# Will this change to a Trainium2 kernel pass its check?

The kernel runs 3 model parts in a row (whispd, granmoe, helium) on the 8 cores of one Trainium2 chip. It is written with Tile and Bass and kept as a source tree under src/, which a build step joins into one file. The check builds it, runs it in the instruction-level simulator with the race detector on, and compares the outputs with a reference. The source before the change passes.

## The change

~~~diff
--- a/src/common/exchange.py
+++ b/src/common/exchange.py
@@ -13,6 +13,11 @@
         inc = self.cc.remote_dma_broadcast_einops(dst, src, remote_sem=sems[ARRIVED], local_sem=sems[SENT], **pattern)
         own = self.k.nc.gpsimd.remote_dma_broadcast_local_sem_inc
         self.k.marks[name] = self.cc.wait_inc(sems[SENT], own, acquire_for_writing=[src], block_collective=True)
+        if name in ("mix1", "mix2", "low", "tokens"):
+            for i in range(7):
+                self.cc.wait_inc(sems[ARRIVED], 2, block_collective=True)
+            self.cc.wait_inc(sems[ARRIVED], 2, acquire=[dst], block_collective=True)
+            return
         self.cc.wait_inc(sems[ARRIVED], inc, acquire=[dst], block_collective=hold)
     def gather(self, name, src, pattern, hold=False):
         self.broadcast(name, src, hold, repeat=pattern)
--- a/src/whispd/loads.py
+++ b/src/whispd/loads.py
@@ -13,7 +13,7 @@
 def loads(k):
     w = {n: k.ins[f"whispd_w_{n}"] for n in ("q", "k", "v", "o", "ck", "cv")}
     x, mem = k.ins["whispd_x"], rows(k.ins["whispd_mem"])
-    inward, qk, _ = VECTORS
+    inward, qk, later = VECTORS
     yield Load("x2", x[:2 * LOW, :].rearrange("(i t) d -> t i d", i=2), slice(0, LOW))
     yield Load("x2", x[2 * LOW:, :].rearrange("(i t) d -> t i d", i=2), slice(LOW, HALF))
     yield from vectors.loads(k, inward)
@@ -31,8 +31,8 @@
     yield row(k, "cv")
     for part, src in zip("AB", heads(w["o"])):
         yield Load(f"wo{part}", src)
+    yield from vectors.loads(k, later)
 def second(k):
-    yield from vectors.loads(k, VECTORS[2])
     yield Load("wcq", rows(k.ins["whispd_w_cq"]))
     yield row(k, "co")
     for part, src in zip("AB", heads(k.ins["whispd_w_co"])):
~~~

## Review

The diff replaces one wait on sems[ARRIVED] in src/common/exchange.py by eight waits of 2 for mix1, mix2, low and tokens, and moves the loads of VECTORS[2] from second to loads. Starting from the first hunk: how does this file allocate the semaphores, compute inc, and use hold and block_collective?

~~~text
$ cat -n src/common/exchange.py | sed -n '1,60p'
1	from contextlib import contextmanager
2	from concourse import bass, mybir
3	from concourse.replica_groups import get_hbm_peer
4	from src.common.dt import GROUP
5	ARRIVED, SENT = range(2)
6	class Exchange:
7	    def __init__(self, k, cc, dsts):
8	        self.k, self.cc, self.dsts = k, cc, dsts
9	    def meet(self):
10	        self.cc.wait_entry_barrier(synchronizes=self.dsts)
11	    def broadcast(self, name, src, hold=False, **pattern):
12	        [dst], sems = self.dsts, self.cc.sems
13	        inc = self.cc.remote_dma_broadcast_einops(dst, src, remote_sem=sems[ARRIVED], local_sem=sems[SENT], **pattern)
14	        own = self.k.nc.gpsimd.remote_dma_broadcast_local_sem_inc
15	        self.k.marks[name] = self.cc.wait_inc(sems[SENT], own, acquire_for_writing=[src], block_collective=True)
16	        self.cc.wait_inc(sems[ARRIVED], inc, acquire=[dst], block_collective=hold)
17	    def gather(self, name, src, pattern, hold=False):
18	        self.broadcast(name, src, hold, repeat=pattern)
19	    def scatter(self, name, src, pattern, hold=False):
20	        self.broadcast(name, src, hold, rearrange=pattern)
21	    def to_pair(self, srcs, dsts, engines, turn):
22	        sems = self.cc.sems[2 * turn:2 * turn + 2]
23	        for arm in self.k.tc.SwitchCoreId([mybir.EngineType.Pool], n=128):
24	            peer = get_hbm_peer(arm.pa)
25	            self.cc.remote_dma_fused([
26	                bass.RemoteDMATransfer(
27	                    dma_engine_mask=mask & peer.peer_dma_mask,
28	                    srcs=[src],
29	                    dsts=[bass.Dst(dst, rid=peer.peer_routing_id, pnc=peer.peer_pid, write_sem=sems[ARRIVED].sem)],
30	                )
31	                for dst, src, mask in zip(dsts, srcs, engines, strict=True)
32	            ], local_sem=sems[SENT])
33	        self.cc.wait_inc(sems[ARRIVED], sum(e.bit_count() for e in engines), acquire=dsts)
34	    def pair_sent(self, name, srcs, engines, turn):
35	        n = sum(e.bit_count() for e in engines)
36	        self.k.marks[name] = self.cc.wait_inc(self.cc.sems[2 * turn + SENT], n, acquire_for_writing=srcs, block_collective=True)
37	@contextmanager
38	def opened(k, *dsts, stream=None, sends=1):
39	    with k.tc.collective(replica_groups=GROUP, shared_outs=list(dsts), sems=2 * sends, stream=stream) as cc:
40	        yield Exchange(k, cc, list(dsts))
~~~

The file shows a collective opened at lines 37-40 with 2 * sends semaphores, inc coming from remote_dma_broadcast_einops at line 13, and hold passed only into block_collective at line 16. From opened, gather and scatter: which calls in src/ use the names mix1, mix2, low and tokens, with which stream, pattern and hold, and where are the marks used?

~~~text
$ grep -rnE 'opened\(|\.(gather|scatter|broadcast|meet)\(|marks|hold=|"(mix1|mix2|low|tokens)"' src
src/schedule.py:49:    for m in ("mix1", "mix2"):
src/schedule.py:53:    with opened(k, k["rx1"][:]) as x:
src/schedule.py:60:        x.gather("mix1", k["mix1"][:], "R p a t -> S p R a t")
src/schedule.py:75:    with opened(k, k["rx2"][:]) as x:
src/schedule.py:85:        x.gather("mix2", k["mix2"][:], "R p a t -> S p R a t")
src/schedule.py:90:    with opened(k, k["rx3"][:]) as x:
src/schedule.py:105:        x.gather("low", k["part"][:].rearrange("p c t -> p (c t)"), "R p n -> S p R n")
src/schedule.py:106:    with opened(k, k["rx3b"][:], stream="side") as x:
src/schedule.py:107:        x.gather("high", k["partb"][:].rearrange("p c t -> p (c t)"), "R p n -> S p R n")
src/schedule.py:112:    with opened(k, *keys[1], *values[1], stream="pair", sends=2) as pair:
src/schedule.py:118:        pair.meet()
src/schedule.py:123:    with opened(k, k["rx5"][:]) as x:
src/schedule.py:130:        x.gather("tokens", k["y5"][:].rearrange("p c t -> p (c t)"), "R p n -> S p R n", hold=True)
src/schedule.py:131:    with opened(k, k["rx6"][:], stream="side") as x:
src/schedule.py:132:        x.scatter("parts", k["yb"][:], "R (S t) d -> S (R t) d")
src/schedule.py:144:    with opened(k, k["rx8"][:]) as x:
src/schedule.py:148:        x.gather("heads", k["hmix"][:], "R p n -> S p R n")
src/schedule.py:149:    with opened(k, k["rx7"][:], stream="side") as x:
src/schedule.py:151:        x.gather("rows", k["y16"][:], "R t d -> S (R t) d")
src/schedule.py:155:    with opened(k, k["rx9"][:]) as x:
src/schedule.py:158:        x.gather("out", k["hy"][:], "R b c -> S b R c")
src/common/ctx.py:8:        self.marks = {}
src/common/stream.py:24:                if one.mark not in k.marks:
src/common/stream.py:26:                self.held = k.marks[one.mark]
src/common/exchange.py:11:    def broadcast(self, name, src, hold=False, **pattern):
src/common/exchange.py:15:        self.k.marks[name] = self.cc.wait_inc(sems[SENT], own, acquire_for_writing=[src], block_collective=True)
src/common/exchange.py:17:    def gather(self, name, src, pattern, hold=False):
src/common/exchange.py:18:        self.broadcast(name, src, hold, repeat=pattern)
src/common/exchange.py:19:    def scatter(self, name, src, pattern, hold=False):
src/common/exchange.py:20:        self.broadcast(name, src, hold, rearrange=pattern)
src/common/exchange.py:36:        self.k.marks[name] = self.cc.wait_inc(self.cc.sems[2 * turn + SENT], n, acquire_for_writing=srcs, block_collective=True)
src/common/exchange.py:38:def opened(k, *dsts, stream=None, sends=1):
src/whispd/cross_attn.py:25:                k.marks.setdefault("keys", mm)
src/whispd/cross_attn.py:51:    turn(k, k["mix2"], k["mixn2"], (0, 2))
src/whispd/plan.py:19:    Buf("mix1", (128, 2, HALF), BF16, "w_in", "w_mix1"),
src/whispd/plan.py:41:    Buf("mix2", (128, 2, HALF), BF16, "w_in", "w_mix2"),
src/whispd/enter.py:24:        k.marks.setdefault("x", norms.row_stats(k, x[:, i, :], 2, st))
src/whispd/self_attn.py:46:    turn(k, k["mix1"], k["mixn1"], (3, 2))
~~~

The grep shows that mix1 (line 60), mix2 (85), low (105) and tokens (130) of src/schedule.py each gather inside an opened collective, and that src/common/stream.py line 24 checks marks. From these lines: what do the collective blocks contain, and where do the load streams loads and second of the diff run?

~~~text
$ cat -n src/schedule.py | sed -n '1,80p'
1	from concourse.mybir import EngineType
2	from src.common import consts, ids, norms, stream, vectors, warm
3	from src.common.background import Background
4	from src.common.dt import ACT
5	from src.common.exchange import opened
6	from src.common.stream import Gate
7	from src.granmoe import config as gconfig, enter as genter, experts, loads as gloads, plan as gplan, result as gresult, select
8	from src.helium import attn, config as hconfig, enter as henter, loads as hloads, out as hout, past, plan as hplan, qkv as hqkv, rope
9	from src.whispd import config as wconfig, cross_attn, enter, ffn, loads as wloads, masks, memory, plan, qkv, result, self_attn
10	from src.whispd.config import LOW
11	from src.whispd.out_proj import Out
12	STAGES = ["w_in", "w_qkv", "w_self", "w_mix1", "w_out1", "w_cq", "w_cross", "w_mix2", "w_out2", "w_up", "w_down", "w_sum",
13	          "g_in", "g_exp", "g_mix", "h_in", "h_qkv", "h_attn", "h_mix", "h_out", "end"]
14	GROUPS = [*wconfig.VECTORS, *hconfig.VECTORS]
15	SHARDS = {**wconfig.SHARDS, **gconfig.SHARDS, **hconfig.SHARDS}
16	def bufs():
17	    small = [*consts.bufs("w_in", "end"), *ids.bufs("w_in", "end"), *vectors.bufs(GROUPS, "w_in", "h_in")]
18	    return [*small, *plan.BUFS, *gplan.BUFS, *hplan.BUFS]
19	def loads(k):
20	    yield from wloads.loads(k)
21	    yield Gate("keys")
22	    yield from wloads.second(k)
23	    for group in hconfig.VECTORS:
24	        yield from vectors.loads(k, group)
25	    yield from gloads.gates(k)
26	    yield from hloads.trig(k)
27	    yield from gloads.loads(k, "g0 u0 [mix2] d0 g1 u1 d1 g2 u2 [low] d2 g3 u3 d3")
28	    yield from hloads.past(k, "k")
29	    yield from hloads.weights(k, "qkv")
30	    yield from hloads.past(k, "v")
31	    yield from hloads.weights(k, "o")
32	def setup(k):
33	    k.ids = ids.Ids(k.nc)
34	    k.vec = vectors.Vectors(k, GROUPS)
35	    k.stream = stream.Stream(k, loads(k))
36	    k.stage("w_in")
37	    k.nc.scalar.preload_act_table_set(norms.TABLES)
38	    consts.make(k)
39	    ids.load(k)
40	    k.vec.widen(wconfig.VECTORS[0])
41	def late_setup(k):
42	    g = k.nc.gpsimd
43	    masks.run(k)
44	    qkv.clear_queries(k, "q")
45	    g.memset(k["kB"][64:, :], 0.0)
46	    qkv.set_ones(k, k["v1"])
47	    g.memset(k["pT1"][:, :, 96:], 0.0)
48	    qkv.set_ones(k, k["cv0"])
49	    for m in ("mix1", "mix2"):
50	        g.memset(k[m][64:, 1, :], 0.0)
51	    memory.twice(k)
52	def self_attention(k, bg):
53	    with opened(k, k["rx1"][:]) as x:
54	        late_setup(k)
55	        k.stage("w_qkv")
56	        qkv.run(k)
57	        k.stage("w_self")
58	        self_attn.run(k, bg)
59	        k.stage("w_mix1")
60	        x.gather("mix1", k["mix1"][:], "R p a t -> S p R a t")
61	def cross_attention(k, bg, pair, keys, values):
62	    bg.step(6)
63	    pair.to_pair(*keys, memory.ENGINES, 0)
64	    pair.pair_sent("keys", keys[0], memory.ENGINES, 0)
65	    qkv.clear_queries(k, "cq")
66	    k.nc.gpsimd.memset(k["pT2"][:, :, 96:], 0.0)
67	    def fill():
68	        k.vec.widen(wconfig.VECTORS[2], 6)
69	        bg.drain()
70	        pair.to_pair(*values, memory.ENGINES, 1)
71	        pair.pair_sent("values", values[0], memory.ENGINES, 1)
72	    k.stage("w_out1")
73	    out = Out(k, "bo_row")
74	    out.run("rx1", "woA", "woB", enter.own_rows(k), "x_1", "h2", "h2T", "whispd_g_c", "whispd_b_c", fill)
75	    with opened(k, k["rx2"][:]) as x:
76	        k.stage("w_cq")
77	        ffn.constants(k)
78	        cross_attn.queries(k)
79	        k.stage("w_cross")
80	        rope.prepare(k)
~~~

Marks are set in src/common/exchange.py lines 15 and 36, src/whispd/cross_attn.py line 25 and src/whispd/enter.py line 24, and are read in src/common/stream.py lines 24 and 26. The waits that the diff adds call the library's wait_inc with a literal 2 in place of inc. Where does lib/ define wait_inc, remote_dma_broadcast_einops and remote_dma_broadcast_local_sem_inc?

~~~text
$ grep -rnE 'def wait_inc|def remote_dma_broadcast|remote_dma_broadcast_(local|remote)_sem_inc|block_collective' lib/concourse
(library or docs, not printed)
~~~

The schedule shows k.vec.widen(VECTORS[2], 6) in fill at line 68 and Gate("keys") ahead of second at line 21; the grep in lib/ led to tile.py line 727 for wait_inc. How does wait_inc treat a partial wait, an executing wait, and the absence of acquire?

~~~text
$ cat -n lib/concourse/tile.py | sed -n '727,806p'
(library or docs, not printed)
~~~

tile.py lines 727-782 say that a wait executing on Pool holds later sends of its collective, and that accesses which this core makes afterwards to a buffer in acquire wait for the arrivals. The eight waits announce 8 * 2 = 16. The earlier grep named bass.py lines 811-855: what inc does the broadcast return for a group of 8, and does it include the own copy?

~~~text
$ cat -n lib/concourse/bass.py | sed -n '811,880p'
(library or docs, not printed)
~~~

bass.py lines 811-846 hand the call on to the base class, so they did not show inc. tile.py line 952, named by the earlier grep, is the collective's own version that returns it. What number does it return for 8 cores, and does it count the core's own copy?

~~~text
$ cat -n lib/concourse/tile.py | sed -n '952,1030p'
(library or docs, not printed)
~~~

tile.py lines 1005-1009 return trigger.ins.remote_sem_inc(), so these lines did not give the number and the own-copy question stays open. Which lines of lib/ or its stubs state remote_sem_inc, or a count of 2 per sender, for a broadcast?

~~~text
$ grep -rnE 'remote_sem_inc|remote_dma_broadcast_einops.*(16|14)|(2|two) (increments )?per (sender|peer|source|core)|(increments|incremented) by (2|two|16|14)' lib/concourse
(library or docs, not printed)
~~~

The grep in lib/ gave only callers and stubs (mybir.pyi lines 1175 and 1192), so it did not show the number. The third hunk moves vectors.loads(k, later). Do the groups in src/common/vectors.py share a staging buffer, and what does widen read?

~~~text
$ cat -n src/common/vectors.py | sed -n '1,60p'
1	from typing import NamedTuple
2	from src.common.arena import Buf
3	from src.common.dt import BF16, F32, P
4	from src.common.stream import Load
5	class Vec(NamedTuple):
6	    name: str
7	    size: int
8	    major: str = "p"
9	    @property
10	    def tiles(self):
11	        return -(-self.size // P)
12	class Group(NamedTuple):
13	    name: str
14	    vecs: tuple
15	    @property
16	    def major(self):
17	        return self.vecs[0].major
18	    @property
19	    def columns(self):
20	        return sum(v.tiles for v in self.vecs)
21	    @property
22	    def staged(self):
23	        if self.major == "p":
24	            return (P, self.columns)
25	        return (self.columns, P) if self.major == "c" else (len(self.vecs), self.vecs[0].size)
26	def bufs(groups, first, last):
27	    for g in groups:
28	        yield Buf(g.name + "_b", g.staged, BF16, first, last)
29	        yield Buf(g.name, (P, g.columns), F32, first, last)
30	def loads(k, group):
31	    at = 0
32	    for i, v in enumerate(group.vecs):
33	        src = k.ins[v.name]
34	        if v.major == "p":
35	            yield Load(group.name + "_b", src[:].rearrange("(p c) -> p c", p=P), (slice(None), slice(at, at + v.tiles)))
36	        elif v.major == "c":
37	            yield Load(group.name + "_b", src[:].rearrange("(r c) -> r c", c=P), slice(at, at + v.tiles))
38	        else:
39	            yield Load(group.name + "_b", src[:].rearrange("(r c) -> r c", r=1), slice(i, i + 1))
40	        at += v.tiles
41	class Vectors:
42	    def __init__(self, k, groups):
43	        self.k, self.at = k, {}
44	        for g in groups:
45	            at = 0
46	            for i, v in enumerate(g.vecs):
47	                self.at[v.name] = (g.name, i, len(g.vecs)) if g.major == "r" else (g.name, at, 1)
48	                at += v.tiles
49	    def widen(self, group, bank=None):
50	        nc, b, out = self.k.nc, self.k[group.name + "_b"], self.k[group.name]
51	        if group.major == "p":
52	            nc.gpsimd.tensor_copy(out[:], b[:])
53	            return
54	        n, width = b.shape
55	        ident = self.k["ident"][:n, :n]
56	        t = self.k.banks.tile(bank, (P, group.columns), BF16, "vec_t")
57	        for c in range(-(-width // P)):
58	            w = min(P, width - c * P)
59	            nc.tensor.transpose(t[:w, c * n:(c + 1) * n], b[:, c * P:c * P + w], ident)
60	            nc.vector.tensor_copy(out[:w, c * n:(c + 1) * n], t[:w, c * n:(c + 1) * n])
~~~

Lines 26-29 give each group its own _b and F32 buffers, and widen reads group.name + "_b"; src/schedule.py line 17 gives them w_in to h_in. The remaining question of the moved loads, from src/common/stream.py lines 24-26 in the earlier grep: how does a Gate hold loads, and can moving loads ahead of Gate("keys") wait on anything?

~~~text
$ cat -n src/common/stream.py | sed -n '1,60p'
1	from typing import NamedTuple
2	from src.common import order
3	RING = 24
4	class Load(NamedTuple):
5	    buf: str
6	    src: object
7	    part: object = slice(None)
8	def pieces(buf, src, width=256):
9	    for at in range(0, src.shape[2], width):
10	        cols = slice(at, at + width)
11	        yield Load(buf, src[:, :, cols], (slice(None), slice(None), cols))
12	class Gate(NamedTuple):
13	    mark: str
14	class Stream:
15	    def __init__(self, k, loads):
16	        self.k, self.loads, self.next, self.count = k, list(loads), 0, 0
17	        self.held = None
18	        self.sems = [k.tc.alloc_semaphore(f"load{i}") for i in range(RING)]
19	    def advance(self):
20	        k = self.k
21	        while self.next < len(self.loads):
22	            one = self.loads[self.next]
23	            if isinstance(one, Gate):
24	                if one.mark not in k.marks:
25	                    return
26	                self.held = k.marks[one.mark]
27	                self.next += 1
28	                continue
29	            if not k.arena.open(one.buf):
30	                return
31	            first = self.next
32	            while self.next < len(self.loads) and getattr(self.loads[self.next], "buf", None) == one.buf:
33	                self.next += 1
34	            self.issue(self.loads[first:self.next])
35	    def issue(self, parts):
36	        k, sem = self.k, self.sems[self.count % RING]
37	        self.count += 1
38	        tile = k[parts[0].buf]
39	        with k.tc.tile_critical(name=f"load_{parts[0].buf}", done={(sem, 16 * len(parts)): [tile[:]]}) as section:
40	            for one in parts:
41	                k.nc.sync.dma_start(out=tile[one.part], in_=one.src).then_inc(sem, 16)
42	        if self.held is not None:
43	            order.after(k, section, self.held, "loads wait for the exchange")
44	            self.held = None
~~~

Lines 24-25 stop the stream at a Gate until its mark exists, and lines 26 and 42-44 order the first section issued after it behind the mark; the moved loads sat directly behind Gate("keys") and now directly before it, so issue order and ring semaphores stay. Still open from the first hunk: what do the docs say of the broadcast's increment, and of a wait at a partial count that several senders can meet?

~~~text
$ grep -rnE 'semaphore race|[Rr]ace detector|partial (count|wait)|any of (the|several|its) (senders|increments|peers)|different (increments|senders|orders)|which (increment|sender|peer)s?|remote_sem|unordered inc|ambiguous' docs
(library or docs, not printed)
~~~

The docs grep pointed at race-detector lines on PSUM, the X-bar and Pool, and showed nothing on partial counts or the broadcast's increment, so both stay open. Which lines of lib/ name a semaphore race, a wait at an intermediate count, or what each sender adds to a semaphore?

~~~text
$ grep -rnE '[Ss]emaphore[ _-]?[Rr]ace|SemRace|(partial|intermediate|lower|smaller) (count|wait|arrival|total|value)|(each|every|one) (sender|peer|source|core).{0,30}(increment|adds|raises)|(adds|raises|increments).{0,20}(two|2|16)\b|(some|any) of the (increments|arrivals|senders)|whichever (peer|sender|core)' lib/concourse
(library or docs, not printed)
~~~

The grep named a SemaphoreRace class (race_detector.pyi line 42) but showed neither what fires it nor what each sender adds, so both stay open. The moved loads are closed by src/common/vectors.py lines 26-29 and src/common/stream.py lines 22-36. Does the run reject the eight partial waits of 2 on sems[ARRIVED] as a race?

## Verdict

1. The change splits the one wait for inc on sems[ARRIVED] (src/common/exchange.py line 16) into eight waits of 2 that execute on Pool for mix1, mix2, low and tokens, and moves the loads of VECTORS[2] before Gate("keys").
2. Moved loads: each group has its own _b and F32 buffers (src/common/vectors.py lines 26-29), live from w_in to h_in (src/schedule.py line 17). They stood directly behind the Gate and now stand directly before it, so the sequence of issues and the ring indices (src/common/stream.py lines 22-36) are kept; widen at src/schedule.py line 68 still reads the same buffer. No reuse of bytes follows.
3. Blocking: src/common/exchange.py issues the send at line 13 before its waits, so the core's own contribution does not stand behind them. A total below 16 would leave the last wait unmet; the value of remote_sem_inc() was not shown, so this is open but likely 16.
4. Before, one wait asked for the whole inc, which no subset of arrivals can meet.
5. Now the first seven waits ask for 2, 4 and so on to 14, on one semaphore that the broadcasts of all cores raise (lines 13 and 39). No line read orders one sender's arrival before another's, so different increments can meet each partial count. This weighs most: lib/ has a SemaphoreRace class, and the detector likely reports it at mix1. Its rule was not read, so that stays open.

Forecast: semaphore race.

## The check

~~~text
tile_stack_whispd_granmoe_helium.py: 47 modules, 1348 lines
E   concourse.bass_interp.WorkerRaceCondition: Worker process crashed during simulation: 1 (exit code 1), 4 (exit code 1), 5 (exit code 1), 7 (exit code 1), 8 (exit code 1)
E   Worker 1 raised bass_rust.SemaphoreRace: core 3 (I-459) increments semaphore 129:collective_4_88 from 2 to 4 and is ordered neither after Pool (I-465)'s wait for it >= 2 nor after core 0 (I-459) (incremented it to 2), which that wait counted: on hardware it may land first and be what that wait saw instead.
E   (The other workers' errors are in this exception's `raised`, and on stderr.)
1 failed
~~~

## Finding the cause

The run answered yes: core 3's increment of semaphore 129:collective_4_88 from 2 to 4 may meet Pool (I-465)'s wait for >= 2 instead of core 0's. One wait for inc with block_collective=True would still execute on Pool. From the names low and tokens in the diff: what stands after them on Pool, in the side and pair streams, that an executing wait could hold?

~~~text
$ cat -n src/schedule.py | sed -n '81,140p'
81	        select.run(k)
82	        past.zeros(k)
83	        cross_attn.run(k)
84	        k.stage("w_mix2")
85	        x.gather("mix2", k["mix2"][:], "R p a t -> S p R a t")
86	    k.vec.widen(hconfig.VECTORS[0], 4)
87	    rope.finish(k, 7)
88	    warm.run(k, 28, 3)
89	def feed_forward(k):
90	    with opened(k, k["rx3"][:]) as x:
91	        k.stage("w_out2")
92	        out = Out(k, "bco_row")
93	        gelu = lambda: k.nc.scalar.preload_act_table(ACT.Gelu_apprx_tanh)
94	        down = []
95	        def fill():
96	            down.append(ffn.Down(k, (6, 7)))
97	            warm.run(k, 4, 5)
98	        out.run("rx2", "wcoA", "wcoB", k["x_1"], "x_2", "h3", "h3T", "whispd_g_m", "whispd_b_m", fill, gelu)
99	        k.stage("w_up")
100	        ffn.up(k)
101	        k.nc.scalar.preload_act_table_set(norms.TABLES)
102	        k.stage("w_down")
103	        down[0].run()
104	        k.stage("w_sum")
105	        x.gather("low", k["part"][:].rearrange("p c t -> p (c t)"), "R p n -> S p R n")
106	    with opened(k, k["rx3b"][:], stream="side") as x:
107	        x.gather("high", k["partb"][:].rearrange("p c t -> p (c t)"), "R p n -> S p R n")
108	    warm.run(k, 28, 2)
109	def whispd(k):
110	    bg = Background(memory.units(k))
111	    keys, values = ([part(k, j) for j in range(2)] for part in (memory.key_parts, memory.value_parts))
112	    with opened(k, *keys[1], *values[1], stream="pair", sends=2) as pair:
113	        warm.run(k, 3, 7)
114	        found = enter.stats(k)
115	        k.stream.advance()
116	        enter.run(k, *found)
117	        k.vec.widen(wconfig.VECTORS[1], 4)
118	        pair.meet()
119	    self_attention(k, bg)
120	    cross_attention(k, bg, pair, keys, values)
121	    feed_forward(k)
122	def granmoe(k):
123	    with opened(k, k["rx5"][:]) as x:
124	        k.stage("g_in")
125	        genter.run(k, (6, 7))
126	        k.stage("g_exp")
127	        experts.run(k, lambda: genter.token_norms(k, 4))
128	        k.stage("g_mix")
129	        gresult.tokens(k, hconfig.ROWS, 0)
130	        x.gather("tokens", k["y5"][:].rearrange("p c t -> p (c t)"), "R p n -> S p R n", hold=True)
131	    with opened(k, k["rx6"][:], stream="side") as x:
132	        x.scatter("parts", k["yb"][:], "R (S t) d -> S (R t) d")
133	    k.nc.scalar.preload_act_table_set(norms.TABLES)
134	    result.high(k, 1)
135	    result.rows(k, 2)
136	    genter.own_rows(k, 3)
137	    past.run(k)
138	def helium(k):
139	    k.stage("h_in")
140	    henter.run(k)
~~~

The lines show that low's gather (line 105) precedes the side gather high (106-107), tokens (130) precedes parts (131-132), and the pair transfers follow mix1 (lines 60-63 with 119-120). They did not show Pool's scheduled order. Does one executing wait for inc remove the SemaphoreRace, and do the four exchanges then complete without a block on Pool?

The message names semaphore 129:collective_4_88: core 3's broadcast (I-459) raises it from 2 to 4, while Pool (I-465) on the receiving core waits for it >= 2, and in this run core 0's broadcast met that wait. Neither increment is ordered before the other, so on hardware core 3's may land first. The loop added to src/common/exchange.py, seven calls of wait_inc(sems[ARRIVED], 2, block_collective=True), sets it off: the counts 2, 4 and so on are Pool waits on a semaphore that several cores raise, so a partial count says nothing of whose data arrived. The old wait at src/common/exchange.py line 16 took the full inc from line 13 in one step. The wait for the full inc, kept on Pool, leaves no partial count.

~~~diff
--- a/src/common/exchange.py
+++ b/src/common/exchange.py
@@ -14,9 +14,7 @@
         own = self.k.nc.gpsimd.remote_dma_broadcast_local_sem_inc
         self.k.marks[name] = self.cc.wait_inc(sems[SENT], own, acquire_for_writing=[src], block_collective=True)
         if name in ("mix1", "mix2", "low", "tokens"):
-            for i in range(7):
-                self.cc.wait_inc(sems[ARRIVED], 2, block_collective=True)
-            self.cc.wait_inc(sems[ARRIVED], 2, acquire=[dst], block_collective=True)
+            self.cc.wait_inc(sems[ARRIVED], inc, acquire=[dst], block_collective=True)
             return
         self.cc.wait_inc(sems[ARRIVED], inc, acquire=[dst], block_collective=hold)
     def gather(self, name, src, pattern, hold=False):
~~~

The check likely passes: each of the four exchanges makes one Pool wait for the full inc, which no subset of the senders can meet, and rx1, rx2, rx3 and rx5 stay acquired. The remaining risk is a block on Pool, which the common send-before-wait order makes unlikely. The moved loads likely change no value.

~~~text
tile_stack_whispd_granmoe_helium.py: 47 modules, 1346 lines
Relative error of output 0 in the simulator: 4.686e-03
Relative error of output 1 in the simulator: 4.886e-03
Relative error of output 2 in the simulator: 5.819e-03
1 passed
~~~

## Why

The hunk in src/common/exchange.py made Pool wait on sems[ARRIVED] in steps of 2, although several cores' broadcasts raise that semaphore. The changed kernel stopped with a SemaphoreRace on 129:collective_4_88: core 0's increment to 2 met Pool's wait for >= 2, but core 3's increment from 2 to 4 was ordered after neither that wait nor core 0's increment, so on hardware it may land first. The message does not say which of the four exchanges this was. The patch replaced only the eight waits by one for inc, still executing on Pool, and left the moved VECTORS[2] loads in place; that version passed.

In these versions, arrival waits for the broadcast's full inc held, with or without block_collective, while splitting four of them into steps of 2 failed.

Read before the verdict: src/common/exchange.py:1-60, src/schedule.py:1-80, lib/concourse/tile.py:727-806, lib/concourse/bass.py:811-880, lib/concourse/tile.py:952-1030, src/common/vectors.py:1-60, src/common/stream.py:1-60.
